# Will this change to a Trainium2 kernel pass its check?

The kernel runs 3 model parts in a row (persimmon, moonl, qwen317) on the 8 cores of one Trainium2 chip. It is written with Tile and Bass and kept as a source tree under src/, which a build step joins into one file. The check builds it, runs it in the instruction-level simulator with the race detector on, and compares the outputs with a reference. The source before the change passes.

## The change

~~~diff
--- a/src/ending.py
+++ b/src/ending.py
@@ -20,47 +20,50 @@
                 x.stack_rows(m.recv5[:, :WIDTH], out[112:128, :WIDTH])
             x.scatter(getattr(m, f"recv{t}")[:, :WIDTH], out[:, :WIDTH])
     with job.section():
-        normed = middle.norm_rows(job, 1, sum_banks)
+        normed = middle.norm_rows(job, middle.sum_rows(job, 1, sum_banks))
         for i, fill in enumerate(left):
             fill(m.banks[2 + i % 2])
         own = middle.flip(job, 1, normed, m.banks[4:6])
         middle.split_tokens(job, normed)
+        qwen317_plan.load_weights(job, [projected])
     x.gather(m.group1[:], own[:])
-    pages = persimmon_tail.pages(job)
-    x.to_first(pages)
     job.act.preload_act_table_set("silu_and_others")
     with job.section():
-        gate_up.blocks(0, range(2))
-        normed = middle.norm_rows(job, 2, sum_banks)
-        gated = gate_up.blocks(0, range(2, HIDDEN_BLOCKS))
+        gate_up.blocks(0, range(3))
+        normed = middle.norm_rows(job, middle.sum_rows(job, 2, sum_banks))
+        gated = gate_up.blocks(0, range(3, HIDDEN_BLOCKS))
         job.result([m.group0], [gated])
         own = middle.flip(job, 2, normed, m.banks[4:6])
         enter.selections(job)
         prepare.tables(job)
     x.gather(m.group2[:], own[:])
     x.stack_rows(m.splits[:].rearrange("p j n -> p (j n)"), m.split_rows[16:32].rearrange("p j n -> p (j n)"))
+    pages = persimmon_tail.pages(job)
+    x.to_first(pages[:2])
     with job.tc.If(job.rank < 1):
-        x.store(job.outs[0], pages, range(len(pages)))
+        x.store(job.outs[0], pages[:2], range(2))
     with job.section():
         gated = gate_up.blocks(1, range(HIDDEN_BLOCKS))
         job.result([m.group1], [gated])
-    with job.section():
-        qwen317_plan.load_weights(job, [projected])
     down(4, 0, 1)
     with job.section():
         gate_up.blocks(2, range(2))
+        copies = enter.pick(job, m.recv5, m.splits, banks)
+    x.to_first(pages[2:])
+    with job.section():
         prepare.clear(job, [attended])
-        copies = enter.pick(job, m.recv5, m.splits, banks)
         gate_up.blocks(2, range(2, 3))
         enter.flip(job, copies, flip_bank)
         gated = gate_up.blocks(2, range(3, HIDDEN_BLOCKS))
         job.result([m.group2], [gated])
         enter.measure(job, copies)
-        project.project(job, m.banks[5])
+        read = project.project(job, m.banks[5])
         qwen317_plan.load_values(job, [gated])
-        finish.clear(job, [gated])
+    with job.tc.If(job.rank < 1):
+        x.store(job.outs[0], pages[2:], range(2, 6))
     down(2, 3)
     with job.section():
+        finish.clear(job, [read])
         scored = attend.scores(job, m.banks[6], flip_bank)
         softened = attend.soften(job, m.banks[6], scored)
         tail.rows_out(job, 1, m.ring(5, 7))
--- a/src/moonl/enter.py
+++ b/src/moonl/enter.py
@@ -5,14 +5,19 @@
 from src.common.tables import column
 from src.moonl.config import BLOCKS, EPS, LATENT, LATENT_BLOCKS, WIDTH, rows
 Op, Act = mybir.AluOpType, mybir.ActivationFunctionType
-def norm(job, part, src, wait, normed):
+def measure(job, part, src, wait, normed):
     room, src, out = job.mem.room3, src[part, :], normed[part, :]
     job.touch(normed, room)
     hold(job.act, *wait, job.normed2_read)
     squared = job.A.tick(job.act.activation(out, src, Act.Square, accum_out=room[part, 0:1]))
-    scaled = inverse_root(job, room[part, 1:2], room[part, 0:1], 1.0 / WIDTH, EPS, squared, part.start)
-    hold(job.dve, scaled)
-    return job.V.tick(job.dve.tensor_scalar(out, src, room[part, 1:2], None, Op.mult))
+    return inverse_root(job, room[part, 1:2], room[part, 0:1], 1.0 / WIDTH, EPS, squared, part.start)
+def scale(job, part, src, measured, normed):
+    job.touch(normed, job.mem.room3)
+    hold(job.dve, measured)
+    scales = job.mem.room3[part, 1:2]
+    return job.V.tick(job.dve.tensor_scalar(normed[part, :], src[part, :], scales, None, Op.mult))
+def norm(job, part, src, wait, normed):
+    return scale(job, part, src, measure(job, part, src, wait, normed), normed)
 def flip(job, half, normed, ready, gain, banks):
     m, n = job.mem, rows(half)
     out = getattr(m, f"own{half}")
--- a/src/moonl/middle.py
+++ b/src/moonl/middle.py
@@ -3,13 +3,13 @@
 from src.common.fold import fold
 from src.common.order import hold
 from src.common.tables import column
+from src.moonl import enter
 from src.moonl.config import BLOCKS, WIDTH
-from src.moonl.enter import norm
 Op, Act = mybir.AluOpType, mybir.ActivationFunctionType
 PIECES = (((0, (0, 1), slice(0, 32)),), ((1, (1,), slice(0, 32)),), ((1, (0,), slice(0, 16)), (0, (2,), slice(32, 48))))
 FLIPPED = ((32, slice(None)), (32, slice(1, 2)), (48, slice(0, 3, 2)))
-def norm_rows(job, group, banks):
-    m, normed = job.mem, []
+def sum_rows(job, group, banks):
+    m, summed = job.mem, []
     for half, tiles, part in PIECES[group]:
         x, res = getattr(m, f"rows{half}"), getattr(m, f"res2{half}")
         received = [getattr(m, f"recv{3 * half + j}") for j in tiles]
@@ -18,8 +18,10 @@
         places = [(j, r[:, :WIDTH]) for j, r in zip(tiles, received)]
         marks, read = fold(job, places, part.stop, WIDTH, banks, x, res, None, part.start)
         job.result(received, [read])
-        normed.append(norm(job, part, res, marks, m.middle_normed))
-    return normed
+        summed.append((part, res, enter.measure(job, part, res, marks, m.middle_normed)))
+    return summed
+def norm_rows(job, summed):
+    return [enter.scale(job, part, res, measured, job.mem.middle_normed) for part, res, measured in summed]
 def flip(job, group, normed, banks):
     m, (rows, keep) = job.mem, FLIPPED[group]
     out = getattr(m, f"owngroup{group}")
--- a/src/moonl/plan.py
+++ b/src/moonl/plan.py
@@ -58,7 +58,7 @@
     put("qraw", (128, 384), BF16, 138496, (7, 7))
     put("yrows0", (48, 1536), BF16, 103424, (10, 11))
     put("yrows1", (32, 1536), BF16, 46080, (10, 11))
-    put("split_rows", (32, 2, 1536), BF16, 173056, (9, 10))
+    put("split_rows", (32, 2, 1536), BF16, 173056, (9, 9))
     put("splits", (128, 2, 1536), BF16, 39936, (9, 11))
     for t in range(5):
         put(f"leaf{t}", (128, 1536), BF16, 90112 + 3072 * (t - 3) if t > 2 else 139264 + 3072 * t, (10, 11) if t > 2 else (11, 11))
--- a/src/moonl/program.py
+++ b/src/moonl/program.py
@@ -6,13 +6,14 @@
     def fill(self):
         if self.fillers:
             self.fillers.pop(0)(self.job.mem.banks[4 if self.last % 2 else 5])
+    def one(self):
+        done, self.last = next(self.steps), self.last + 1
+        return done
     def tile(self):
         self.fill()
-        while True:
-            done, self.last = next(self.steps), self.last + 1
-            if done:
-                return done
+        while not (done := self.one()):
             self.fill()
+        return done
 def attention_and_middle(job, steps, fillers):
     m, x = job.mem, job.exchange
     run = Steps(job, steps, 1)
@@ -26,11 +27,11 @@
     tile(ORDER[1])
     tile(ORDER[2])
     with job.section():
-        normed = middle.norm_rows(job, 0, m.ring(2, 3))
+        summed = middle.sum_rows(job, 0, m.ring(2, 3))
+        assert run.one() is None
+        own = middle.flip(job, 0, middle.norm_rows(job, summed), m.banks[0:2])
+    x.gather(m.group0[:], own[:])
     tile(ORDER[3])
-    with job.section():
-        own = middle.flip(job, 0, normed, m.banks[4:6])
-    x.gather(m.group0[:], own[:])
     tile(ORDER[4])
     assert next(steps, None) is None
 
--- a/src/persimmon/plan.py
+++ b/src/persimmon/plan.py
@@ -56,8 +56,8 @@
     put("flipped1", (128, 16, 48), BF16, 195072, (1, 4))
     put("rows0", (48, 2048), BF16, 196608, (0, 11))
     put("rows1", (48, 2048), BF16, 200704, (0, 11))
-    for t in range(6):
-        put(f"page{t}", (128, 2048), BF16, 49152 + 4096 * t, (9, 9))
+    for t, at in enumerate((98304, 102400, 173056, 177152, 24576, 28672)):
+        put(f"page{t}", (128, 2048), BF16, at, (9, 9) if t < 2 else (10, 10))
     put("table16", (128, 560), BF16, 204800, (0, 11))
     put("vec_cols", (128, 128), F32, 205920, (0, 11))
     put("bias_rows", (33, 2048), BF16, 206432, (1, 7))
--- a/src/qwen317/plan.py
+++ b/src/qwen317/plan.py
@@ -9,9 +9,9 @@
 def place(mem):
     put = mem.place
     put("kcache", (128, 16, 512), BF16, 106496, (7, 11))
-    put("wqkv3", (128, 16, 512), BF16, 57344, (10, 11))
-    put("wo3", (128, 2, 2048), BF16, 49152, (10, 11))
-    put("spread_o", (128, 2, 8, 128), BF16, 28672, (11, 11))
+    put("wqkv3", (128, 16, 512), BF16, 57344, (8, 10))
+    put("wo3", (128, 2, 2048), BF16, 49152, (8, 11))
+    put("spread_o", (128, 2, 8, 128), BF16, 57344, (11, 11))
     put("vcache", (128, 16, 4, 128), BF16, 73728, (10, 11))
     put("spread_q", (128, 16, 32), BF16, 98304, (10, 11))
     put("spread_p", (128, 4, 16, 32), BF16, 99328, (10, 11))
@@ -23,7 +23,7 @@
     put("twice3", (128, 2, 32), BF16, 139104, (9, 11))
     put("x3", (32, 2048), BF16, 122880, (10, 11))
     put("width_gain3", (128, 16), BF16, 210216 // 32 * 32 + 32, (8, 11))
-    put("partials3", (128, 8, 1, 256), BF16, 24576, (11, 11))
+    put("partials3", (128, 8, 1, 256), BF16, 33792, (11, 11))
     put("squares3", (32, 2048), BF16, 126976, (11, 11))
     put("y3", (128, 256), BF16, 177152, (11, 11))
     put("y2", (128, 256), BF16, 177664, (11, 11))
--- a/src/qwen317/project.py
+++ b/src/qwen317/project.py
@@ -32,4 +32,5 @@
     hold(dve, last, scaled)
     spread = m.stats3[:, 4:6].unsqueeze(2).broadcast_to([ROWS, 2, HEAD])
     job.qk3_ready = V.tick(dve.tensor_tensor(m.qkr3[:], m.turned3[:], spread, Op.mult))
+    return full
 
--- a/src/schedule.py
+++ b/src/schedule.py
@@ -20,7 +20,7 @@
         moonl_plan.load_attention(job, [mark])
     with job.tc.manual_schedule():
         opened = persimmon_program.opening(job, VECTORS)
-        with job.exchange.block([t[:] for t in buffers], sends=36):
+        with job.exchange.block([t[:] for t in buffers], sends=37):
             persimmon_program.attention_and_up(job, *opened, attended, raised)
             units, steps, projected = handover.down_and_entry(job)
             fillers = ending.fillers(job)
~~~

## Review

No result has been printed yet; the change moves tiles, page stores, weight loads and the exchange send count. This opens src/ending.py to see the order of sections, exchanges and loads before the change.

~~~text
$ cat -n src/ending.py | sed -n '1,80p'
1	from src.moonl import middle, mlp, tail
2	from src.moonl.config import HIDDEN_BLOCKS, WIDTH
3	from src.persimmon import tail as persimmon_tail
4	from src.qwen317 import attend, enter, finish, prepare, project
5	from src.qwen317 import plan as qwen317_plan
6	def fillers(job):
7	    job.key_marks = [None] * 8
8	    return [lambda bank, pair=pair: prepare.flip_keys(job, pair, bank) for pair in range(8)]
9	def run(job, projected, attended, left):
10	    m, x = job.mem, job.exchange
11	    banks, sum_banks, flip_bank = m.ring(0, 1, 2, 3), m.ring(6, 7), m.banks[4]
12	    gate_up = mlp.GateUp(job)
13	    def down(*tiles):
14	        for t in tiles:
15	            out = job.send_rows()
16	            with job.section():
17	                copies, _ = mlp.down(job, t, out, banks, gate_up.ready)
18	                job.result([out], copies)
19	            if t == 4:
20	                x.stack_rows(m.recv5[:, :WIDTH], out[112:128, :WIDTH])
21	            x.scatter(getattr(m, f"recv{t}")[:, :WIDTH], out[:, :WIDTH])
22	    with job.section():
23	        normed = middle.norm_rows(job, 1, sum_banks)
24	        for i, fill in enumerate(left):
25	            fill(m.banks[2 + i % 2])
26	        own = middle.flip(job, 1, normed, m.banks[4:6])
27	        middle.split_tokens(job, normed)
28	    x.gather(m.group1[:], own[:])
29	    pages = persimmon_tail.pages(job)
30	    x.to_first(pages)
31	    job.act.preload_act_table_set("silu_and_others")
32	    with job.section():
33	        gate_up.blocks(0, range(2))
34	        normed = middle.norm_rows(job, 2, sum_banks)
35	        gated = gate_up.blocks(0, range(2, HIDDEN_BLOCKS))
36	        job.result([m.group0], [gated])
37	        own = middle.flip(job, 2, normed, m.banks[4:6])
38	        enter.selections(job)
39	        prepare.tables(job)
40	    x.gather(m.group2[:], own[:])
41	    x.stack_rows(m.splits[:].rearrange("p j n -> p (j n)"), m.split_rows[16:32].rearrange("p j n -> p (j n)"))
42	    with job.tc.If(job.rank < 1):
43	        x.store(job.outs[0], pages, range(len(pages)))
44	    with job.section():
45	        gated = gate_up.blocks(1, range(HIDDEN_BLOCKS))
46	        job.result([m.group1], [gated])
47	    with job.section():
48	        qwen317_plan.load_weights(job, [projected])
49	    down(4, 0, 1)
50	    with job.section():
51	        gate_up.blocks(2, range(2))
52	        prepare.clear(job, [attended])
53	        copies = enter.pick(job, m.recv5, m.splits, banks)
54	        gate_up.blocks(2, range(2, 3))
55	        enter.flip(job, copies, flip_bank)
56	        gated = gate_up.blocks(2, range(3, HIDDEN_BLOCKS))
57	        job.result([m.group2], [gated])
58	        enter.measure(job, copies)
59	        project.project(job, m.banks[5])
60	        qwen317_plan.load_values(job, [gated])
61	        finish.clear(job, [gated])
62	    down(2, 3)
63	    with job.section():
64	        scored = attend.scores(job, m.banks[6], flip_bank)
65	        softened = attend.soften(job, m.banks[6], scored)
66	        tail.rows_out(job, 1, m.ring(5, 7))
67	        tail.rows_out(job, 0, m.ring(5, 7))
68	    x.to_first(tail.pages(job, range(5)))
69	    with job.section():
70	        mixed = attend.values(job, m.banks[7], flip_bank, softened)
71	        finish.product(job, mixed, m.banks[0])
72	    x.gather(m.partials3[:], m.y3[:].rearrange("p (k c) -> p k c", k=1))
73	    with job.tc.If(job.rank < 1):
74	        x.store(job.outs[1], tail.pages(job, range(5)), range(5))
75	    with job.section():
76	        finish.tokens(job, m.banks[6])
77	        finish.total(job, m.partials3, m.banks[6])
78	    with job.tc.If(job.rank < 1):
79	        finish.store(job)
~~~

src/ending.py lines 28 to 43 show six pages sent and stored in one step before the change, ahead of down(4, 0, 1). The exchange now gets sends=37. Which files exist in src/, and where is the exchange class likely defined?

~~~text
$ wc -l src/*
     1 src/NAME
   206 src/build.py
    35 src/common/arena.py
   130 src/common/attend.py
    43 src/common/exchange.py
    27 src/common/flip.py
    21 src/common/fold.py
    37 src/common/job.py
    23 src/common/norms.py
    26 src/common/order.py
    21 src/common/products.py
    21 src/common/stream.py
    50 src/common/tables.py
     7 src/common/warm.py
    79 src/ending.py
    75 src/handover.py
     9 src/main.py
    36 src/moonl/attention.py
    12 src/moonl/config.py
    61 src/moonl/enter.py
    40 src/moonl/middle.py
    41 src/moonl/mlp.py
   108 src/moonl/plan.py
    35 src/moonl/program.py
   108 src/moonl/project.py
    15 src/moonl/tail.py
    26 src/persimmon/attention.py
     7 src/persimmon/config.py
    32 src/persimmon/middle.py
    41 src/persimmon/mlp.py
    45 src/persimmon/norm_in.py
    76 src/persimmon/opening.py
   106 src/persimmon/plan.py
    72 src/persimmon/program.py
    15 src/persimmon/qkv.py
    96 src/persimmon/rotate.py
    17 src/persimmon/tail.py
    68 src/qwen317/attend.py
     5 src/qwen317/config.py
    57 src/qwen317/enter.py
    49 src/qwen317/finish.py
    74 src/qwen317/plan.py
    40 src/qwen317/prepare.py
    34 src/qwen317/project.py
    28 src/schedule.py
  2155 total
~~~

The diff shows the exchange block with sends=36 before the change; the listing shows src/common/exchange.py with 43 lines. How does it count sends and order them against targets?

~~~text
$ cat -n src/common/exchange.py | sed -n '1,43p'
1	from contextlib import contextmanager
2	from concourse import mybir
3	from concourse.replica_groups import get_cc_xor_peer_info
4	CORES = 8
5	ALL = [list(range(CORES))]
6	class Exchange:
7	    def __init__(self, job):
8	        self.job, self.call, self.used = job, None, 0
9	    @contextmanager
10	    def block(self, buffers, sends):
11	        with self.job.tc.collective(replica_groups=ALL, sems=sends, shared_outs=buffers) as self.call:
12	            self.used = 0
13	            yield
14	    def send(self, dst, src, **pattern):
15	        sem = self.call.sems[self.used]
16	        self.used += 1
17	        count = self.call.remote_dma_broadcast_einops(dst, src, remote_sem=sem, **pattern)
18	        self.call.wait_inc(sem, count, acquire=[dst])
19	    def scatter(self, dst, src):
20	        self.send(dst, src, rearrange="R (S i) n -> S (R i) n")
21	    def gather(self, dst, src):
22	        self.send(dst, src, repeat="R p k i -> S p R k i")
23	    def stack_rows(self, dst, src):
24	        self.send(dst, src, repeat="R p n -> S (R p) n")
25	    def to_first(self, pages):
26	        sem = self.call.sems[self.used]
27	        self.used += 1
28	        for arm in self.job.tc.SwitchCoreId([mybir.EngineType.Pool], n=128):
29	            rank = arm.logical % CORES
30	            first = arm.logical - rank
31	            if rank:
32	                peer = get_cc_xor_peer_info(arm.logical, rank)
33	                to = dict(pid=peer.peer_pid, routing_id=peer.peer_routing_id, dma_engine_mask=peer.peer_dma_mask)
34	                for page, rows in pages:
35	                    self.call.remote_dma(page[16 * rank : 16 * rank + 16, :], rows, remote_sem=sem, **to)
36	            else:
37	                masks = [get_cc_xor_peer_info(first + r, r).peer_dma_mask for r in range(1, CORES)]
38	                count = len(pages) * sum(m.bit_count() for m in masks)
39	                self.call.wait_inc(sem, count, acquire=[page[:] for page, _ in pages])
40	    def store(self, out, pages, tiles):
41	        for t, (page, rows) in zip(tiles, pages):
42	            self.job.sp.dma_start(out[128 * t : 128 * t + 16, :], rows)
43	            self.job.sp.dma_start(out[128 * t + 16 : 128 * t + 128, :], page[16:, :])
~~~

The exchange sends through job.tc and acquires its targets on arrival. What do job.section, job.result and job.touch do in src/common/job.py?

~~~text
$ cat -n src/common/job.py | sed -n '1,37p'
1	from contextlib import contextmanager
2	from src.common.arena import Arena
3	from src.common.exchange import Exchange
4	from src.common.order import Clock, hold
5	from src.common.stream import Stream
6	class Job:
7	    def __init__(self, tc, ins, outs):
8	        self.tc, self.nc, self.ins, self.outs = tc, tc.nc, ins, outs
9	        nc = tc.nc
10	        self.pe, self.dve, self.act, self.pool, self.sp = nc.tensor, nc.vector, nc.scalar, nc.gpsimd, nc.sync
11	        self.P, self.V, self.A, self.G = (Clock(tc, f"{n}_count") for n in ("pe", "dve", "act", "pool"))
12	        self.mem = Arena(nc)
13	        self.early, self.late = tc.alloc_semaphore("section_open"), tc.alloc_semaphore("section_result")
14	        self.stream = Stream(self, depth=12)
15	        self.exchange = Exchange(self)
16	        self.rank, self.rank_on_act = self.sp.partition_id(), self.act.partition_id()
17	        self.done, self.results, self.sends = None, [], 0
18	    @contextmanager
19	    def section(self):
20	        self.done, self.results = {(self.early, 1): [], (self.late, 1): []}, []
21	        with self.tc.tile_critical(done=self.done):
22	            self.pe.nop().then_inc(self.early, 1)
23	            yield
24	            hold(self.pool, *self.results)
25	            self.pool.nop().then_inc(self.late, 1)
26	        self.done = None
27	    def send_rows(self):
28	        self.sends = self.sends % 3 + 1
29	        return getattr(self.mem, f"send{self.sends - 1}")
30	    def touch(self, *tensors):
31	        listed = self.done[self.early, 1]
32	        for t in tensors:
33	            if all(t.name != x.name for x in listed):
34	                listed.append(t[:])
35	    def result(self, tensors, marks):
36	        self.done[self.late, 1] += [t[:] for t in tensors]
37	        self.results += marks
~~~

src/common/job.py shows touched tensors freed at the early mark, so overlaps need marks or results. Which tiles and phases does src/moonl/plan.py place, and which byte offsets do they take?

~~~text
$ cat -n src/moonl/plan.py | sed -n '1,80p'
1	import concourse.bass as bass
2	import numpy as np
3	from src.common import attend
4	from src.common.arena import BF16, F32
5	EIGHT, FOUR = ("core_a", "core_b", "hbm"), ("core_a", "core_b")
6	SHARDS = {
7	    "moonl_w_q": (None, FOUR),
8	    "moonl_w_lift": (None, FOUR),
9	    "moonl_w_o": (FOUR, None),
10	    "moonl_w_gate": (None, EIGHT),
11	    "moonl_w_up": (None, EIGHT),
12	    "moonl_w_down": (EIGHT, None),
13	}
14	VECTORS = [f"moonl_{n}" for n in ("g_a", "g_c", "g_m")]
15	def place(mem):
16	    put = mem.place
17	    put("tokens0", (128, 8, 12, 48), BF16, 24576, (5, 7))
18	    put("tokens1", (128, 8, 12, 32), BF16, 33792, (5, 7))
19	    put("group0", (128, 8, 12, 32), BF16, 24576, (8, 9))
20	    put("group1", (128, 8, 12, 16), BF16, 30720, (8, 9))
21	    put("group2", (128, 8, 12, 32), BF16, 33792, (8, 9))
22	    put("latent0", (128, 8, 4, 48), BF16, 39936, (5, 7))
23	    put("latent1", (128, 8, 4, 32), BF16, 43008, (5, 7))
24	    put("v2", (128, 5, 256), BF16, 45056, (7, 8))
25	    put("krT", (128, 5, 128), BF16, 47616, (7, 8))
26	    put("wq2", (128, 12, 384), BF16, 49152, (1, 7))
27	    put("wkv", (128, 12, 448), BF16, 58368, (1, 7))
28	    put("wlift", (128, 3, 512), BF16, 69120, (1, 7))
29	    put("wgu", (128, 12, 1024), BF16, 73728, (5, 9))
30	    put("wo2", (128, 2, 1536), BF16, 98304, (5, 8))
31	    put("wdn2", (128, 4, 1536), BF16, 139264, (7, 10))
32	    put("qnT", (128, 2, 5, 128), BF16, 151552, (7, 8))
33	    put("knT", (128, 2, 5, 128), BF16, 154112, (7, 8))
34	    put("hid2T", (128, 4, 5, 128), BF16, 151552, (9, 10))
35	    put("res20", (48, 1536), F32, 156672, (8, 11))
36	    put("res21", (32, 1536), F32, 164864, (8, 11))
37	    attend.place(mem, "m_", 173056, (8, 8))
38	    put("own0", (128, 12, 48), BF16, 193536, (5, 7))
39	    put("ownlat0", (128, 4, 48), BF16, 194688, (5, 7))
40	    put("own1", (128, 12, 32), BF16, 195072, (5, 7))
41	    put("ownlat1", (128, 4, 32), BF16, 195840, (5, 7))
42	    put("owngroup0", (128, 12, 32), BF16, 193536, (8, 10))
43	    put("owngroup1", (128, 12, 16), BF16, 194304, (8, 10))
44	    put("owngroup2", (128, 12, 32), BF16, 194688, (8, 10))
45	    put("entry_normed", (48, 1536), BF16, 156672, (6, 7))
46	    put("middle_normed", (48, 1536), BF16, 130048, (8, 9))
47	    put("lat32", (48, 128), F32, 104448, (5, 7))
48	    put("latn", (48, 512), BF16, 104960, (5, 7))
49	    put("room3", (128, 8), F32, 210816, (5, 11))
50	    put("own_angles", (48, 2, 2, 32), BF16, 210848, (1, 7))
51	    put("angles2", (128, 2, 5, 32), BF16, 211104, (1, 7))
52	    put("odd_flag", (128, 1), F32, 211744, (0, 8))
53	    put("qrT", (128, 5, 128), BF16, 122880, (7, 8))
54	    put("wide_angles", (128, 2, 5, 128), BF16, 176896, (5, 7))
55	    put("latp", (128, 3, 5, 128), BF16, 173056, (7, 7))
56	    put("qt", (128, 384), F32, 135424, (7, 7))
57	    put("qx", (128, 384), F32, 136960, (7, 7))
58	    put("qraw", (128, 384), BF16, 138496, (7, 7))
59	    put("yrows0", (48, 1536), BF16, 103424, (10, 11))
60	    put("yrows1", (32, 1536), BF16, 46080, (10, 11))
61	    put("split_rows", (32, 2, 1536), BF16, 173056, (9, 10))
62	    put("splits", (128, 2, 1536), BF16, 39936, (9, 11))
63	    for t in range(5):
64	        put(f"leaf{t}", (128, 1536), BF16, 90112 + 3072 * (t - 3) if t > 2 else 139264 + 3072 * t, (10, 11) if t > 2 else (11, 11))
65	    for i in range(2):
66	        put(f"turn2_{i}", (128, 5, 128), F32, 124160 + 2560 * i, (7, 7))
67	        put(f"silu{i}", (128, 384), F32, 162816 + 8192 * i, (9, 10))
68	def load_projections(job, after):
69	    m, ins, load = job.mem, job.ins, job.stream.load
70	    job.touch(m.wq2, m.wkv, m.wlift, m.angles2, m.own_angles, m.odd_flag)
71	    odd = job.rank % 2
72	    by_block = lambda name: ins[f"moonl_{name}"].rearrange("(k p) c -> p k c", p=128)
73	    job.wkv_mark = load(m.wkv[:], by_block("w_kv"), after)
74	    job.wq2_marks = []
75	    for h in range(2):
76	        for first, width, at in ((0, 128, 128 * h), (128, 64, 256 + 64 * h)):
77	            src = by_block("w_q")[:, :, bass.ds(odd * 192 + (192 * h + first), width)]
78	            job.wq2_marks.append(load(m.wq2[:, :, at : at + width], src, after))
79	    job.wlift_mark = load(m.wlift[:], by_block("w_lift")[:, :, bass.ds(odd * 256, 512)], after)
80	    job.angle2_marks = []
~~~

The diff and src/moonl/plan.py give placements: pages 0 and 1 move to 98304 and 102400 behind wo2, pages 2 and 3 to 173056 and 177152 behind split_rows, pages 4 and 5 to 24576 and 28672 behind group0 and group1; wqkv3 moves to phase 8 and spread_o to 57344. The hazards are remote page writes into bytes that core 0 still reads, and spread_o over wqkv3. A further hazard is that banks 0 and 1 now serve middle.flip inside a section with one attention step. What do the entry and the attention steps in src/handover.py do with sections and banks?

~~~text
$ cat -n src/handover.py | sed -n '1,75p'
1	from src.common.attend import advance
2	from src.moonl import attention, enter, project
3	from src.moonl import plan as moonl_plan
4	from src.moonl.config import HALVES, ORDER, WIDTH, rows
5	from src.persimmon import mlp, tail
6	from src.qwen317 import plan as qwen317_plan
7	def norm_entry(job, half):
8	    m = job.mem
9	    job.tail_marks[half] = tail.rows_out(job, HALVES[half], m.ring(6, 7))[-1:]
10	    own = getattr(m, f"rows{half}")[:, :WIDTH]
11	    return enter.norm(job, slice(0, rows(half)), own, job.tail_marks[half], m.entry_normed)
12	def first_half(job, banks):
13	    m, x = job.mem, job.exchange
14	    for t in range(5):
15	        out = job.send_rows()
16	        with job.section():
17	            if t == 3:
18	                project.widen_angles(job)
19	                attention.silence_copy(job)
20	            if t == 4:
21	                normed = norm_entry(job, 0)
22	            copies, _ = mlp.down(job, t, out, banks, (job.up_ready, *job.wdn_marks))
23	            job.result([out], copies)
24	        x.scatter(getattr(m, f"recv{t}")[:], out[:])
25	    with job.section():
26	        own, flipped = enter.flip(job, 0, m.entry_normed, normed, "moonl_g_a", m.banks[4:6])
27	    x.gather(m.tokens0[:], own[:])
28	    return own, flipped
29	def second_half(job, banks, own, flipped):
30	    m, x, out = job.mem, job.exchange, job.send_rows()
31	    projection = project.Projection(job)
32	    with job.section():
33	        ready = enter.latent(job, 0, own, flipped, m.banks[6])
34	        first, _ = mlp.down(job, 5, out, banks, (), range(2))
35	        lat = enter.flip_latent(job, 0, ready, m.banks[7])
36	        job.touch(out)
37	    x.gather(m.latent0[:], lat[:])
38	    with job.section():
39	        normed = norm_entry(job, 1)
40	        rest, lowered = mlp.down(job, 5, out, banks, (), range(2, 4))
41	        job.result([out], [*first, *rest])
42	        own, flipped = enter.flip(job, 1, m.entry_normed, normed, "moonl_g_a", m.banks[4:6])
43	        moonl_plan.load_down(job, 0, [lowered])
44	    x.gather(m.tokens1[:], own[:])
45	    x.scatter(m.recv5[:], out[:])
46	    with job.section():
47	        project.turn_tables(job, m.banks[4], [lowered])
48	        ready = enter.latent(job, 1, own, flipped, m.banks[6])
49	        asked = projection.queries(0)
50	        job.result([m.tokens0], [asked])
51	        moonl_plan.load_down(job, 1, [asked])
52	        lat = enter.flip_latent(job, 1, ready, m.banks[7])
53	    x.gather(m.latent1[:], lat[:])
54	    return projection
55	def down_and_entry(job):
56	    m, banks = job.mem, job.mem.ring(0, 1, 2, 3)
57	    job.tail_marks, job.normed2_read, job.latn_read = [None, None], None, None
58	    job.wdn2_marks, job.kcache_marks = [None] * 2, [None] * 4
59	    projection = second_half(job, banks, *first_half(job, banks))
60	    units = attention.begin(job, projection.marks)
61	    steps = units.tiles(ORDER, job.send_rows)
62	    with job.section():
63	        projection.arrange(0)
64	        qwen317_plan.load_keys(job, (0, 1), [projection.keys_values(0)])
65	        advance(steps, 2)
66	        tail.rows_out(job, (5,), m.ring(4, 5, 7))
67	        advance(steps, 2)
68	        projection.banks, projection.swap_banks = m.ring(0, 1, 7), m.ring(4)
69	        asked = projection.queries(1)
70	        job.result([m.tokens1], [asked])
71	        projection.arrange(1)
72	        full = projection.keys_values(1)
73	        qwen317_plan.load_keys(job, (2, 3), [asked])
74	        qwen317_plan.load_small(job, [asked])
75	    return units, steps, full
~~~

src/handover.py takes the steps from units.tiles and advances them four times. Which banks, marks and tiles does src/common/attend.py use for scores?

~~~text
$ cat -n src/common/attend.py | sed -n '1,80p'
1	from concourse import mybir
2	from src.common.arena import BF16, F32
3	from src.common.order import Ring, Slot, hold
4	Op, Act = mybir.AluOpType, mybir.ActivationFunctionType
5	AX = mybir.AxisListType
6	def place(mem, prefix, at, phases):
7	    for i in range(2):
8	        mem.place(f"{prefix}probs{i}", (128, 768), BF16, at + 1536 * i, phases)
9	        mem.place(f"{prefix}probsT{i}", (128, 768), BF16, at + 3072 + 1536 * i, phases)
10	        mem.place(f"{prefix}mixT{i}", (128, 256), BF16, at + 6144 + 512 * i, phases)
11	    mem.place(f"{prefix}soft_room", (128, 8), F32, at + 7168, phases)
12	def advance(steps, n):
13	    for _ in range(n):
14	        assert next(steps) is None
15	def finish(steps):
16	    while (done := next(steps)) is None:
17	        pass
18	    return done
19	class Unit:
20	    def __init__(self, tile, head):
21	        self.tile, self.head, self.keys = tile, head, 128 * (tile + 1)
22	class Attention:
23	    def __init__(self, job, view):
24	        m = job.mem
25	        self.job, self.view = job, view
26	        self.score_banks = Ring([m.banks[0:2], m.banks[2:4]])
27	        self.flip_banks, self.mix_bank = m.ring(4, 5), m.banks[6]
28	        self.out_banks, self.late_banks = m.ring(7), m.ring(7, 0, 1, 2, 3)
29	        pair = lambda name: Ring([Slot(getattr(m, f"{view.prefix}{name}{i}")) for i in range(2)])
30	        self.probs, self.flips, self.mixes = pair("probs"), pair("probsT"), pair("mixT")
31	        self.room = getattr(m, f"{view.prefix}soft_room")
32	        self.rooms = Ring([self.room[:, 2 * i : 2 * i + 2] for i in range(4)])
33	        self.chunks, self.copies = [], []
34	    def tiles(self, tiles, send):
35	        units = [Unit(t, h) for t in tiles for h in range(self.view.heads)]
36	        n = len(units)
37	        for i in range(-2, n + 1):
38	            if i + 2 < n:
39	                self.scores(units[i + 2])
40	            if 0 <= i + 1 < n:
41	                self.soften(units[i + 1])
42	            done = [self.output(self.out_banks)] if len(self.chunks) > 1 and self.view.chunks_a_step > 1 else []
43	            if 0 <= i < n:
44	                self.flip(units[i])
45	            if i >= 1:
46	                self.mix(units[i - 1])
47	            if self.chunks:
48	                done.append(self.output(self.out_banks))
49	            if i >= 1 and units[i - 1].head == self.view.heads - 1:
50	                self.collect(units[i - 1], send())
51	            yield done[-1] if done else None
52	        while self.chunks:
53	            yield self.output(self.late_banks)
54	    def scores(self, u):
55	        job, pe = self.job, self.job.pe
56	        banks = self.score_banks.next()
57	        u.pair, u.banks = banks[0].pair, banks if u.keys > 512 else banks[:1]
58	        job.touch(u.pair, job.mem.table16, *self.view.operands[0])
59	        hold(pe, *(b.free for b in u.banks), *self.view.score_marks(u.tile))
60	        for start in range(0, u.keys, 512):
61	            stop = min(start + 512, u.keys)
62	            terms = self.view.score_terms(u.head, u.tile, slice(start, stop))
63	            for j, (q, k) in enumerate(terms):
64	                ends = stop < u.keys and j == len(terms) - 1
65	                pe.matmul(u.pair[:, start:stop], q, k, start=j == 0, stop=ends)
66	        u.scored = job.P.tick(pe.matmul(u.pair[:, u.keys - 128 : u.keys], job.ident, job.causal, start=False, stop=True))
67	    def soften(self, u):
68	        job = self.job
69	        u.probs, room = self.probs.next(), self.rooms.next()
70	        top, u.total = room[:, 0:1], room[:, 1:2]
71	        job.touch(u.pair, self.room, u.probs.t)
72	        u.p, s = u.probs.t[:, : u.keys], u.pair[:, : u.keys]
73	        hold(job.dve, u.scored)
74	        maxed = job.V.tick(job.dve.tensor_reduce(top, s, AX.X, Op.max, negate=True))
75	        hold(job.act, maxed, u.probs.free)
76	        u.exped = job.A.tick(job.act.activation(u.p, s, Act.Exp, bias=top, accum_out=u.total))
77	        for bank in u.banks:
78	            bank.free = u.exped
79	    def flip(self, u):
80	        job, dve, pe = self.job, self.job.dve, self.job.pe
~~~

src/common/attend.py places the step at hand after the last scores on banks 0 and 1. Which reads of wqkv3 does the mark full in src/qwen317/project.py cover, the mark that is to guard spread_o at 57344?

~~~text
$ cat -n src/qwen317/project.py | sed -n '1,34p'
1	from concourse import mybir
2	from src.common.norms import inverse_root
3	from src.common.order import hold
4	from src.qwen317.config import BLOCKS, EPS, HEAD, ROWS
5	Op, Act = mybir.AluOpType, mybir.ActivationFunctionType
6	def project(job, bank):
7	    m, pe, act, dve, V = job.mem, job.pe, job.act, job.dve, job.V
8	    job.touch(m.h3T, m.wqkv3, m.qk3, m.v3, m.turned3, m.crossed3, m.junk3, m.qkr3, m.stats3, m.turn3, bank.pair)
9	    hold(pe, job.h3_ready, bank.free, *job.wqkv3_marks)
10	    out = bank.f32[:ROWS, :]
11	    for k in range(BLOCKS):
12	        last = pe.matmul(out, m.h3T[:, k, :], m.wqkv3[:, k, :], start=k == 0, stop=k == BLOCKS - 1)
13	    full = job.P.tick(last)
14	    q, k = m.qk3[:, 0, :], m.qk3[:, 1, :]
15	    hold(dve, full, job.pick3_ready)
16	    first = V.tick(dve.tensor_scalar(q, out[:, :HEAD], m.stats3[:, 13:14], None, Op.mult))
17	    dve.tensor_scalar(k, out[:, 256:384], m.stats3[:, 1:2], None, Op.mult)
18	    dve.tensor_scalar(m.v3[:], out[:, 384:], m.stats3[:, 1:2], None, Op.mult)
19	    hold(dve, first)
20	    bank.free = V.tick(dve.scalar_tensor_tensor(q, out[:, HEAD:256], m.stats3[:, 14:15], q, Op.mult, Op.add))
21	    hold(act, bank.free)
22	    for j, x in enumerate((q, k)):
23	        squared = job.A.tick(act.activation(m.junk3[:], x, Act.Square, accum_out=m.stats3[:, 2 + j : 3 + j]))
24	        hold(act, squared)
25	    scaled = inverse_root(job, m.stats3[:, 4:6], m.stats3[:, 2:4], 1.0 / HEAD, EPS, squared)
26	    hold(dve, bank.free, job.turn3_ready)
27	    dve.tensor_tensor(m.turned3[:], m.qk3[:], m.turn3[:, 0], Op.mult)
28	    dve.tensor_tensor(m.crossed3[:, :, :64], m.qk3[:, :, 64:], m.turn3[:, 1, :, :64], Op.mult)
29	    last = V.tick(dve.tensor_tensor(m.crossed3[:, :, 64:], m.qk3[:, :, :64], m.turn3[:, 1, :, 64:], Op.mult))
30	    hold(dve, last)
31	    last = V.tick(dve.tensor_tensor(m.turned3[:], m.turned3[:], m.crossed3[:], Op.add))
32	    hold(dve, last, scaled)
33	    spread = m.stats3[:, 4:6].unsqueeze(2).broadcast_to([ROWS, 2, HEAD])
34	    job.qk3_ready = V.tick(dve.tensor_tensor(m.qkr3[:], m.turned3[:], spread, Op.mult))
~~~

The mark full is ticked on the last wqkv3 product. Which tiles and waits does src/qwen317/enter.py use in pick, now issued ahead of clear?

~~~text
$ cat -n src/qwen317/enter.py | sed -n '1,57p'
1	from concourse import mybir
2	from src.common.norms import inverse_root
3	from src.common.order import hold
4	from src.common.tables import adder
5	from src.qwen317.config import BLOCKS, EPS, GROUP, ROWS, SEQUENCES, SOURCE, WIDTH
6	Op, Act = mybir.AluOpType, mybir.ActivationFunctionType
7	def selections(job):
8	    m = job.mem
9	    job.touch(m.twice3, m.table16)
10	    chosen = job.ident[:, SEQUENCES * SOURCE : SEQUENCES * SOURCE + SEQUENCES], adder(job, 0, SEQUENCES)
11	    for j, columns in enumerate(chosen):
12	        twice = m.twice3[:, j, :].rearrange("p (b g) -> p b g", g=GROUP)
13	        job.pool.tensor_copy(twice, columns.unsqueeze(2).broadcast_to([128, SEQUENCES, GROUP]))
14	def pick(job, stacked, splits, banks):
15	    m, pe, copies = job.mem, job.pe, []
16	    job.touch(m.x3, m.twice3)
17	    hold(pe, job.turn3_ready)
18	    for i in range(3):
19	        bank, cut = banks.next(), slice(512 * i, 512 * i + 512)
20	        job.touch(bank.pair)
21	        hold(pe, bank.free)
22	        out = bank.f32[:ROWS, :]
23	        for j in range(2):
24	            pe.matmul(out, m.twice3[:, 0, :], splits[:, j, cut], start=j == 0, stop=False)
25	        read = job.P.tick(pe.matmul(out, m.twice3[:, 1, :], stacked[:, cut], start=False, stop=True))
26	        if i == 1:
27	            hold(job.act, read)
28	            bank.free = job.A.tick(job.act.activation(m.x3[:, cut], out, Act.Copy))
29	        else:
30	            hold(job.dve, read)
31	            bank.free = job.V.tick(job.dve.tensor_copy(m.x3[:, cut], out))
32	        copies.append(bank.free)
33	        if i == 0:
34	            bank.free = job.V.tick(job.dve.tensor_copy(m.x3[:, 1536:], out))
35	            copies.append(bank.free)
36	    job.result([stacked, splits], [read])
37	    return copies
38	def flip(job, copies, bank):
39	    m, pe, dve = job.mem, job.pe, job.dve
40	    job.touch(m.x3, m.h3T, m.table16, m.width_gain3, bank.pair)
41	    hold(pe, bank.free, *copies)
42	    blocks = m.x3[:].rearrange("b (c k) -> b k c", k=BLOCKS)
43	    for k in range(BLOCKS):
44	        last = pe.transpose(bank.b16[:, ROWS * k : ROWS * k + ROWS], blocks[:, k, :], job.ident[:ROWS, :ROWS])
45	    hold(dve, job.P.tick(last), *job.small3_marks)
46	    gain = m.width_gain3[:].unsqueeze(2).broadcast_to([128, BLOCKS, ROWS])
47	    src = bank.b16[:, : ROWS * BLOCKS].rearrange("p (k i) -> p k i", k=BLOCKS)
48	    bank.free = job.h3_ready = job.V.tick(dve.tensor_tensor(m.h3T[:], src, gain, Op.mult))
49	def measure(job, copies):
50	    m, act, dve, V = job.mem, job.act, job.dve, job.V
51	    s = lambda i: m.stats3[:, i : i + 1]
52	    job.touch(m.x3, m.squares3, m.stats3, m.pick)
53	    hold(act, *copies)
54	    squared = job.A.tick(act.activation(m.squares3[:], m.x3[:], Act.Square, accum_out=s(0)))
55	    scaled = inverse_root(job, s(1), s(0), 1.0 / WIDTH, EPS, squared)
56	    hold(dve, scaled, *job.small3_marks)
57	    job.pick3_ready = V.tick(dve.tensor_scalar(m.stats3[:, 13:15], m.pick[:, 0:2], s(1), None, Op.mult))
~~~

The pick in src/qwen317/enter.py holds its section result on the last read of recv5 and splits. Does flip_rows in src/common/flip.py hold and set the free mark of its banks, as banks 0 and 1 now require?

~~~text
$ cat -n src/common/flip.py | sed -n '1,27p'
1	from concourse import mybir
2	from src.common.order import hold
3	Op, Act = mybir.AluOpType, mybir.ActivationFunctionType
4	def flip_rows(job, block, rows, blocks, banks, out, gain, bias=None, wait=(), keep=slice(None)):
5	    pe, half, marks = job.pe, (blocks + 1) // 2, []
6	    runs = lambda ap: ap.rearrange("p (j i) -> p j i", i=16)
7	    job.touch(job.mem.table16)
8	    hold(pe, *wait)
9	    for which, bank in enumerate(banks):
10	        ks = range(half) if which == 0 else range(half, blocks)
11	        job.touch(bank.pair)
12	        hold(pe, bank.free)
13	        for at, k in enumerate(ks):
14	            last = pe.transpose(bank.b16[:, rows * at : rows * at + rows], block(k), job.ident[:rows, :rows])
15	        full = job.P.tick(last)
16	        hold(job.dve if which else job.act, full)
17	        for at, k in enumerate(ks):
18	            piece, dst = runs(bank.b16[:, rows * at : rows * at + rows])[:, keep], runs(out[:, k, :])
19	            if which == 0:
20	                last = job.act.activation(dst, piece, Act.Identity, bias=bias(k) if bias else 0.0, scale=gain(k))
21	            elif bias:
22	                last = job.dve.tensor_scalar(dst, piece, gain(k), bias(k), Op.mult, Op.add)
23	            else:
24	                last = job.dve.tensor_scalar(dst, piece, gain(k), None, Op.mult)
25	        bank.free = (job.V if which else job.A).tick(last)
26	        marks.append(bank.free)
27	    return marks, full
~~~

flip_rows holds and sets the free mark of its banks. Which marks does clear in src/qwen317/finish.py take, and is spread_o touched where it lies over weights?

~~~text
$ cat -n src/qwen317/finish.py | sed -n '1,49p'
1	import concourse.bass as bass
2	from concourse import mybir
3	from src.common.order import hold
4	from src.common.warm import keep
5	from src.qwen317.config import GROUP, SEQUENCES
6	Op, Act = mybir.AluOpType, mybir.ActivationFunctionType
7	PARTS, PART = 8, 256
8	def clear(job, after):
9	    m, pool = job.mem, job.pool
10	    job.touch(m.spread_o)
11	    hold(pool, *after)
12	    job.output_cleared = job.G.tick(pool.memset(m.spread_o[:], 0.0))
13	def spread(job, src):
14	    flat = job.mem.spread_o[:].rearrange("p g n c -> p (g n c)")
15	    steps = [[128 * PARTS, GROUP], [128 + SEQUENCES, PARTS], [1, SEQUENCES]]
16	    places = bass.AP(tensor=flat.tensor, offset=flat.offset, ap=[flat.ap[0], *steps])
17	    heads = src.rearrange("p (b g) -> p g b", g=GROUP).unsqueeze(2).broadcast_to([128, GROUP, PARTS, SEQUENCES])
18	    return job.dve.tensor_copy(places, heads)
19	def product(job, mixed, bank):
20	    m, pe = job.mem, job.pe
21	    job.touch(m.spread_o, m.wo3, m.y3, bank.pair)
22	    hold(pe, mixed, job.wo3_mark, bank.free)
23	    out, ends = bank.f32[:, :PART], GROUP * PARTS - 1
24	    for g in range(GROUP):
25	        for n in range(PARTS):
26	            at = g * PARTS + n
27	            last = pe.matmul(out, m.spread_o[:, g, n, :], m.wo3[:, g, PART * n : PART * n + PART], start=at == 0, stop=at == ends)
28	    hold(job.dve, job.P.tick(last))
29	    bank.free = job.V.tick(job.dve.tensor_copy(m.y3[:], out))
30	    job.result([m.y3], [bank.free])
31	def tokens(job, bank):
32	    m, pe = job.mem, job.pe
33	    job.touch(m.x3, m.place3, bank.pair)
34	    hold(pe, bank.free, job.turn3_ready)
35	    for n in range(PARTS):
36	        at = PART * n % 1536
37	        pe.matmul(bank.f32[:, :PART], m.place3[:, 112 - 16 * n : 240 - 16 * n], m.x3[:, at : at + PART], start=n == 0, stop=False)
38	def total(job, received, bank):
39	    m, pe, dve = job.mem, job.pe, job.dve
40	    job.touch(m.table16, m.y2, bank.pair)
41	    for r in range(8):
42	        last = pe.matmul(bank.f32[:, :PART], job.ident, received[:, r, 0, :], start=False, stop=r == 7)
43	    read = job.P.tick(last)
44	    hold(dve, read)
45	    bank.free = job.V.tick(dve.tensor_copy(m.y2[:], bank.f32[:, :PART]))
46	    job.result([m.y2, received], [bank.free, read])
47	def store(job):
48	    for n in range(PARTS):
49	        job.sp.dma_start(job.outs[2][:, PART * n : PART * n + PART], job.mem.y2[16 * n : 16 * n + 16, :])
~~~

In src/qwen317/finish.py clear touches spread_o and holds the pool on the marks it is given. What do the rest of the attention steps yield, and how do their chunks free banks that the middle flip now shares?

~~~text
$ cat -n src/common/attend.py | sed -n '79,130p'
79	    def flip(self, u):
80	        job, dve, pe = self.job, self.job.dve, self.job.pe
81	        hold(dve, u.exped)
82	        inverted = job.V.tick(dve.reciprocal(u.total, u.total))
83	        hold(dve, inverted)
84	        ready = job.V.tick(dve.tensor_scalar(u.p, u.p, u.total, None, Op.mult))
85	        u.bank = self.flip_banks.next()
86	        job.touch(u.bank.pair, self.room, u.probs.t, job.mem.table16)
87	        hold(pe, ready, u.bank.free)
88	        for k in range(u.tile + 1):
89	            cut = slice(128 * k, 128 * k + 128)
90	            last = pe.transpose(u.bank.b16[:, cut], u.p[:, cut], job.ident)
91	        u.probs.free = u.turned = job.P.tick(last)
92	    def mix(self, u):
93	        job, pe, view = self.job, self.job.pe, self.view
94	        u.flips = self.flips.next()
95	        job.touch(u.flips.t, self.mix_bank.pair, u.bank.pair, *view.operands[1])
96	        hold(job.dve, u.turned, u.flips.free)
97	        u.bank.free = job.V.tick(job.dve.tensor_copy(u.flips.t[:, : u.keys], u.bank.b16[:, : u.keys]))
98	        hold(pe, u.bank.free, *view.value_marks(u.tile))
99	        if u.head == 0:
100	            hold(pe, self.mix_bank.free)
101	        rows, cols = view.mix_place(u.head)
102	        for k in range(u.tile + 1):
103	            flipped = u.flips.t[:, 128 * k : 128 * k + 128]
104	            last = pe.matmul(self.mix_bank.f32[rows, cols], view.values(u.head, k), flipped, start=k == 0, stop=k == u.tile)
105	        u.flips.free = u.mixed = job.P.tick(last)
106	    def collect(self, u, out):
107	        job, slot = self.job, self.mixes.next()
108	        job.touch(slot.t, self.mix_bank.pair)
109	        hold(job.act, u.mixed, slot.free)
110	        self.mix_bank.free = job.A.tick(job.act.activation(slot.t[:], self.mix_bank.f32[:, :256], Act.Copy))
111	        self.chunks = [(u.tile, slot, self.mix_bank.free, out, n) for n in range(self.view.chunks)]
112	    def output(self, banks):
113	        job, pe, view = self.job, self.job.pe, self.view
114	        tile, slot, mixed, out, n = self.chunks.pop(0)
115	        bank, cut = banks.next(), slice(512 * n, 512 * n + 512)
116	        job.touch(bank.pair, slot.t, out, *view.operands[2])
117	        hold(pe, mixed, bank.free, *view.out_marks)
118	        for k in range(2):
119	            last = pe.matmul(bank.f32, slot.t[:, 128 * k : 128 * k + 128], view.out_weights(k, cut), start=k == 0, stop=k == 1)
120	        slot.free = self.read = job.P.tick(last)
121	        if (banks is self.late_banks or view.dve_copies) and n % 2:
122	            hold(job.dve, slot.free)
123	            bank.free = job.V.tick(job.dve.tensor_copy(out[:, cut], bank.f32))
124	        else:
125	            hold(job.act, slot.free)
126	            bank.free = job.A.tick(job.act.activation(out[:, cut], bank.f32, Act.Copy))
127	        self.copies.append(bank.free)
128	        if n == view.chunks - 1:
129	            copies, self.copies = self.copies, []
130	            return tile, out, copies
~~~

Pages 2 and 3 lie over split_rows, a broadcast source. The other hazards traced close on read lines; the order of a broadcast's source reads stays open. Does the changed kernel pass?

## Verdict

1. The change moves the six pages, sends two before pick and four after it, loads qwen317 weights sooner, splits the middle norm and moves spread_o and partials3.
2. Pages 0 and 1 follow wo2. Section results before their send hold the group 2 norm, which folds recv3 and recv2; those need each peer's last wo2 product.
3. Pages 4 and 5 (24576 to 32768) follow group0 and group1. The pick result holds the read of recv5 (src/qwen317/enter.py line 36); down(4) waits for group 1.
4. Pages 2 and 3 follow split_rows. The pick proves arrival of core 0's copy at the page's sender. That every peer's copy has left split_rows was not shown. This weighs most and stays open.
5. The earlier load lies over wq2, wkv and wlift; projected is the mark that keys_values(1) returns, issued after queries(1).
6. spread_o (57344) overwrites wqkv3 after full, the mark of the last wqkv3 product.
7. partials3 (33792 to 37888) lies on group2; the senders folded recv2 and recv3 first.
8. Banks 0 and 1: the last scores were softened before, and flip_rows holds and sets free. Step 9 yields None, since one chunk remains.
9. One more to_first makes 37 sends.

Forecast: passes.

## The check

~~~text
tile_stack_persimmon_moonl_qwen317.py: 43 modules, 2005 lines
Relative error of output 0 in the simulator: 3.856e-03
Relative error of output 1 in the simulator: 5.331e-03
Relative error of output 2 in the simulator: 5.058e-03
1 passed
~~~

## What the pass rests on

The check passed, with three outputs near 4e-3 to 5e-3 relative error. The trace left one order open, the peers' page writes over core 0's split_rows; for group0 and group1 it rested on the pick result and down(4), which no run has yet tested. This moves the send of pages 2 to 5 ahead of the pick section. Does the detector find the page writes unordered with core 0's reads?

The send of pages 2 to 5 stands after the section of enter.pick, whose result makes Pool wait for the read of recv5 and splits. A peer thus writes into core 0 only after core 0 has sent its part of recv5, which follows its gate and up products of group0 and group1. With the send ahead of that section a peer has no receipt for the end of those reads. The page writes at 24576, 28672 and 173056 should then race on core 0 with reads of group0 or group1, or with the broadcast from split_rows.

~~~diff
--- a/src/ending.py
+++ b/src/ending.py
@@ -46,10 +46,10 @@
         gated = gate_up.blocks(1, range(HIDDEN_BLOCKS))
         job.result([m.group1], [gated])
     down(4, 0, 1)
+    x.to_first(pages[2:])
     with job.section():
         gate_up.blocks(2, range(2))
         copies = enter.pick(job, m.recv5, m.splits, banks)
-    x.to_first(pages[2:])
     with job.section():
         prepare.clear(job, [attended])
         gate_up.blocks(2, range(2, 3))
~~~

The build should succeed and the run should end with a RaceCondition on core 0 (worker 1), between a remote page write from a peer and an access to group0, group1 or split_rows.

~~~text
tile_stack_persimmon_moonl_qwen317.py: 43 modules, 2005 lines
E   concourse.bass_interp.WorkerRaceCondition: Worker process crashed during simulation: 1 (exit code 1)
E   Worker 1 raised bass_rust.RaceCondition: Multi-core race on timed_kernel/page4_164: prior op issued by core 0, current op issued by core 2 (detected on core 0)
E   WRITE(timed_kernel/page4_164) without proper synchronization with prior op READ(timed_kernel/group0_175) which is core 0 PE instruction #1550, but this WRITE is only synchronized with core 0 PE instructions through #1459.
E   Prior Instruction I-4735 :  PE Matmult wait:S[dve_count]>=316 out=[dt.float32@pair1_set+512:[[1024, 128], [1, 256]]] in=[dt.bfloat16@timed_kernel/group0_175_set:[[3072, 128], [384, 8], [1, 32]], dt.bfloat16@timed_kernel/wgu_185_set+896:[[12288, 128], [1, 128]]] start_tensor_calc=True stop_tensor_calc=False tile_size=(128, 128) tile_position=(0, 0)  layer=timed_kernel
E   Current Instruction I-5340 :  PL RemoteDMAHostgenTriggerAnt out=[dt.bfloat16@timed_kernel/page4_164_set+65536:[[2048, 16], [1, 2048]]] in=[dt.bfloat16@timed_kernel/rows1_159_set+32768:[[2048, 16], [1, 2048]]] local_sem_update=SyncUpdate(sync_type='semaphore', id=165, ant_name='DMAHOSTGEN3_88', update_mode='sem-add-imm', update_value=16, update_reg=None) dma_engine_masks=[65535] alu_ops=[0] n_srcs=[1] n_dsts=[1] dst_core_ids=[4] dst_routing_ids=[0] dst_write_sems=[159] dst_write_sem_names=['collective_34_88'] src_core_ids=[256] src_read_sems=[256] src_read_sem_names=['']  layer=timed_kernel
E   Prior READ AP: PhysicalAccessPattern(ap=[[3072, 128], [384, 8], [1, 32]], offset=0, dtype=dt.bfloat16, dynamic_ap_info=None, memref='timed_kernel/group0_175', memsetref='timed_kernel/group0_175_set', shape_register=None, bass_ap=None)
E   Current WRITE AP: PhysicalAccessPattern(ap=[[2048, 16], [1, 2048]], offset=65536, dtype=dt.bfloat16, dynamic_ap_info=None, memref='timed_kernel/page4_164', memsetref='timed_kernel/page4_164_set', shape_register=None, bass_ap=None)
E   Shadow view of prior READ:1844
E   Shadow view of current WRITE:2016
E   Prior Instruction Traceback:
E     File "test_sim_stack_persimmon_moonl_qwen317.py", line 1161, in test_tile_stack_persimmon_moonl_qwen317
E       _rtest()
E     File "test_sim_stack_persimmon_moonl_qwen317.py", line 867, in test_tile_stack_persimmon_moonl_qwen317
E       _ret = tile_stack_persimmon_moonl_qwen317_kernel(tc, ins, outs)
E     File "src/main.py:9, in tile_stack_persimmon_moonl_qwen317_kernel
E       schedule__run(common_job__Job(tc, ins, outs))
E     File "src/schedule.py:28, in schedule__run
E       ending__run(job, projected, units.read, fillers)
E     File "src/ending.py:34, in ending__run
E       gated = gate_up.blocks(0, range(3, moonl_config__HIDDEN_BLOCKS))
E     File "src/moonl/mlp.py:24, in blocks
E       last = pe.matmul(bank.f32[:, :width], w, tokens[:, :, k, :], start=k == 0, stop=k == moonl_config__BLOCKS - 1)
E   Current Instruction Traceback:
E     File "test_sim_stack_persimmon_moonl_qwen317.py", line 1161, in test_tile_stack_persimmon_moonl_qwen317
E       _rtest()
E     File "test_sim_stack_persimmon_moonl_qwen317.py", line 867, in test_tile_stack_persimmon_moonl_qwen317
E       _ret = tile_stack_persimmon_moonl_qwen317_kernel(tc, ins, outs)
E     File "src/main.py:9, in tile_stack_persimmon_moonl_qwen317_kernel
E       schedule__run(common_job__Job(tc, ins, outs))
E     File "src/schedule.py:28, in schedule__run
E       ending__run(job, projected, units.read, fillers)
E     File "src/ending.py:49, in ending__run
E       x.to_first(pages[2:])
E     File "src/common/exchange.py:35, in to_first
E       self.call.remote_dma(page[16 * rank : 16 * rank + 16, :], rows, remote_sem=sem, **to)
E     File "concourse/tile.py", line 1128, in remote_dma
1 failed
~~~

## Why

In the changed src/ending.py the send of pages 2 to 5 stands after the section with enter.pick, whose result makes Pool wait for the last read of recv5 and splits. Core 0's share of recv5 comes from down(4), which waits for the group1 products, and these follow those of group0. With the send ahead of that section, the run gave a RaceCondition on core 0: core 2's write of page4 against the PE read of group0. The runs do not isolate the other moves, nor pages 2 and 3 over split_rows. Page writes from peers into reused bytes of core 0 held where the send followed a section that had read data core 0 sent after its last matmul reads of those bytes; page4 raced where its send preceded that section.

Read before the verdict: src/ending.py:1-80, src/common/exchange.py:1-43, src/common/job.py:1-37, src/moonl/plan.py:1-80, src/handover.py:1-75, src/common/attend.py:1-80, src/qwen317/project.py:1-34, src/qwen317/enter.py:1-57, src/common/flip.py:1-27, src/qwen317/finish.py:1-49, src/common/attend.py:79-130.
